# Will this change to a Trainium2 kernel pass its check?

The kernel runs 4 model parts in a row (lintf, samvit, mingru, tinystar) on the 8 cores of one Trainium2 chip. It is written with Tile and Bass and kept as a source tree under src/, which a build step joins into one file. The check builds it, runs it in the instruction-level simulator with the race detector on, and compares the outputs with a reference. The source before the change passes.

## The change

~~~diff
--- a/src/common/stream.py
+++ b/src/common/stream.py
@@ -28,9 +28,6 @@
     def unpark(self, *names):
         for name in names:
             self.issue(self.parked.pop(name))
-    def aside(self, lane, dst, src, ready):
-        lane.after(ready)
-        return self.load([(dst, src)], lane.engine)
     def hold(self, mark):
         if mark is not None:
             self.nc.sync.wait_ge(mark.sem, mark.count)
--- a/src/schedule.py
+++ b/src/schedule.py
@@ -55,28 +55,28 @@
             nc.gpsimd.remote_dma_hostgen_rebase()
             k, mine = l_attend.stage(p)
             states = exchange.gather(p, "states", t("l.states"), t("l.mine").rearrange("p j f -> p (j f)"), mine)
-            p.stream.through("s.wv", after=states.here)
+            p.stream.through("s.wq", after=states.here)
             y = l_mlp.stage(p, l_mix.stage(p, k, states))
             s_attend.ahead(p)
             s_attend.prepare(p)
             warm.spin(p, 0, 4)
             rows = exchange.swap(p, "rows", t("l.pair")[:, 0, :], t("l.pair")[:, 1, :], y)
-            p.stream.through("s.down0", after=rows.here)
+            p.stream.through("s.up2", after=rows.here)
             qk, v = s_attend.stage(p, side, [y, rows.there])
             folds = m_windows.prepare(p)
             mT = s_scores.stage(p, qk, v)
             heads = exchange.swap(p, "heads", t("s.other"), t("s.mT").rearrange("p j r -> p (j r)"), mT)
-            p.stream.through("m.gate0", after=heads.here)
+            p.stream.through("m.wo1", after=heads.here)
             s_mlp.early(p, mT)
             part = s_mlp.stage(p, heads)
             exchange.to_first(p, "y0", [(slots.by_rank(p.gathered["y0"]), t("l.pair")[:, 1, :])], None)
             halves = exchange.scatter(p, "halves", t("s.halves"), t("s.part"), part, "R (m S j) c -> S (R m j) c", m=4, j=4)
-            p.stream.through("m.up0", after=halves.here)
+            p.stream.through("m.gate1", after=halves.here)
             doubled = t_keys.double(p)
             t_keys.turn(p, range(0, 5), (6, 7, 4, 5), doubled)
             piece, y1 = m_windows.stage(p, folds, halves.there)
             pieces = exchange.gather(p, "pieces", t("m.pieces"), t("m.piece").rearrange("p k r -> p (k r)"), piece)
-            p.stream.through("m.down0", after=pieces.here)
+            p.stream.through("m.up1", after=pieces.here)
             ready = ahead(p)
             t_keys.turn(p, range(5, 8), (4, 5, 6, 7), doubled)
             warm.spin(p, 1, 4)
--- a/src/tinystar/attend.py
+++ b/src/tinystar/attend.py
@@ -1,8 +1,9 @@
-from src.common.isa import ALU, FN, X, XY
+from src.common.isa import ALU, FN, XY
 from src.common.turn import bf16
 from src.tinystar import config as C
+from src.tinystar.query import keep_values, new_values
 from src.tinystar.residual import early
-SIZES = (384, 321)
+ODD = 321
 MIX = 3
 def scores(p, g, q, k):
     t, pair = p.t, p.pairs[1 + g]
@@ -11,15 +12,14 @@
         for half in range(2):
             lo = 64 * half
             lane = p.pe.after(q, k, p.bank[2 + 2 * g].free, p.bank[3 + 2 * g].free)
-            last = s == 3 and half == 1
-            m = (lane if last else lane.quiet).matmul(pair[out, half, 0:384], t("t.qq")[lo : lo + 64, b, :], t("t.kT")[lo : lo + 64, b, :, :].rearrange("p i n -> p (i n)"), start=True, stop=True)
-    return m
+            lane.quiet.matmul(pair[out, half, 0:384], t("t.qq")[lo : lo + 64, b, :], t("t.kT")[lo : lo + 64, b, :, :].rearrange("p i n -> p (i n)"), start=True, stop=True)
+    ones = t("ident")[0:1, 0:1].to_broadcast([1, 128])
+    return p.pe.after(p.voids).matmul(pair[:, 1, ODD:384], ones, t("t.void"), start=False, stop=True, skip_group_check=True)
 def highest(p, g, m):
     return p.dve.after(m).tensor_reduce(p.t("t.top")[:, g : g + 1], p.pairs[1 + g][:, :, 0:384], XY, ALU.max, negate=True)
 def raised(p, g, top):
     t, pair = p.t, p.pairs[1 + g]
-    for half, n in enumerate(SIZES):
-        m = p.act.after(top, p.zeros).activation(t("t.pr")[:, g, half, 0:n], pair[:, half, 0:n], FN.Exp, bias=t("t.top")[:, g : g + 1], accum_out=t("t.tot")[:, g, half : half + 1])
+    m = p.act.after(top).activation(t("t.pr")[:, g, :, :], pair[:, :, 0:384], FN.Exp, bias=t("t.top")[:, g : g + 1], accum_out=t("t.tot")[:, g : g + 1])
     p.bank[2 + 2 * g].free = p.bank[3 + 2 * g].free = m
     return m
 def weights(p, g, m):
@@ -31,15 +31,15 @@
         k = (lane if j == 5 else lane.quiet).transpose(dst[:, j, :], t("t.pr")[:, g, j % 2, a : a + 128], t("ident"))
     bank.free = p.dve.after(k).tensor_copy(t("t.prT")[:, g, :, :], dst)
     return bank.free
-def values(p, g, m, v):
+def values(p, g, m, v, blocks):
     t, out = p.t, p.bank[MIX].ap[:, 64 * g : 64 * g + 64]
-    for j in range(6):
+    for j in blocks:
         n = 128 if j < 5 else 65
         for s in range(C.PER_GROUP):
             b, rows = C.PER_GROUP * g + s, slice(C.PAD * s, C.PAD * s + C.PAD)
             lane = p.pe.after(m, p.stream.mark("t.vn"), v if j == 5 else None, p.bank[MIX].free)
-            last = j == 5 and s == 3
-            r = (lane if last else lane.quiet).matmul(out[rows, :], t("t.prT")[:n, g, j, rows], t("t.vn")[:n, b, j, :], start=j == 0, stop=j == 5)
+            last = j == 5 and s == 3 and g == C.GROUPS - 1
+            r = (lane if last else lane.quiet).matmul(out[rows, :], t("t.prT")[:n, g, j, rows], t("t.vn")[:n, b, j, :], start=j == 0, stop=j == 5, skip_group_check=True)
     return r
 def collected(p, m, inv):
     t, bank = p.t, p.bank[0]
@@ -58,14 +58,17 @@
 def stage(p, q, k, v):
     groups = range(C.GROUPS)
     raw = [scores(p, g, q, k) for g in groups]
+    new = new_values(p, v)
     tops = [highest(p, g, raw[g]) for g in groups]
     marks = [raised(p, g, tops[g]) for g in groups]
+    kept = [keep_values(p, part) for part in new]
     by_keys = [weights(p, 0, marks[0])]
     for g in groups:
         if g < 2:
             by_keys.append(weights(p, g + 1, marks[g + 1]))
-        m = values(p, g, by_keys[g], v)
+        values(p, g, by_keys[g], None, range(5))
+    for g in groups:
+        m = values(p, g, None, kept, (5,))
     early(p)
-    d = p.dve.after(marks[-1]).tensor_reduce(p.t("t.inv"), p.t("t.tot"), X, ALU.add)
-    return collected(p, m, p.dve.after(d).reciprocal(p.t("t.inv"), p.t("t.inv")))
+    return collected(p, m, p.dve.after(marks[-1]).reciprocal(p.t("t.inv"), p.t("t.tot")))
 
--- a/src/tinystar/config.py
+++ b/src/tinystar/config.py
@@ -2,6 +2,7 @@
 SCALE = 0.125
 SEQS = 12
 TOTAL = 96
+VOID = -32768.0
 GROUPS, PER_GROUP, PAD = 3, 4, 32
 GAIN_A, BIAS_A, GAIN_M, BIAS_M = range(4)
 TILES_A, TILES_M = 0, 24
--- a/src/tinystar/plan.py
+++ b/src/tinystar/plan.py
@@ -14,6 +14,7 @@
         ("t.rows", (4, 768), BF16),
         ("t.eighth", (2, 768), BF16),
         ("t.pick", (12, 96), F32),
+        ("t.void", (1, 63), BF16),
     ]),
     *pack("w4", 0, (FIRST, A), [
         ("t.kn", (128, 12, 6, 64), BF16),
@@ -39,7 +40,7 @@
         ("t.yT", (128, 6, 12), BF16),
         ("t.vnew", (12, 64), BF16),
         ("t.top", (128, 3), F32),
-        ("t.tot", (128, 3, 2), F32),
+        ("t.tot", (128, 3), F32),
         ("t.inv", (128, 3), F32),
         ("t.mix", (128, 3, 64), BF16),
         ("t.mT", (128, 6, 12), BF16),
--- a/src/tinystar/query.py
+++ b/src/tinystar/query.py
@@ -13,11 +13,12 @@
     p.bias_q = pool.after(m).tensor_scalar(bias, bias, C.SCALE, None, ALU.mult)
     pool.tensor_copy(t("t.swap")[:, 0:64], t("ident")[:, 64:128])
     pool.tensor_copy(t("t.swap")[:, 64:128], t("ident")[:, 0:64])
+    p.voids = pool.memset(t("t.void"), C.VOID)
     pool.after(p.stream.mark("t.pick")).tensor_copy(t("t.sel"), t("t.pick"))
 def prepare(p, free):
     pool, t = p.pool.after(free), p.t
     roots(p)
-    p.zeros = [pool.memset(t("t.qq"), 0.0), pool.memset(t("t.pr")[:, :, 1, 320:384], 0.0)]
+    p.zeros = pool.memset(t("t.qq"), 0.0)
 def affine(p, out, src, tiles, gain, bias, mark):
     four = p.t("t.cols")[:, tiles : tiles + 24].rearrange("p (k v) -> p k v", v=4)
     column = lambda v: four[:, :, v : v + 1].to_broadcast([128, 6, B])
@@ -64,5 +65,20 @@
     steps = rows_by(t("t.hT"), t("t.wv"), slice(0, 64)) + [bias_row(p, t("t.rows"), C.ROW_V, slice(0, 64), B)]
     v = chain(p, vb.ap[:B, 0:64], steps, [hT, vb.free, p.stream.mark("t.wv")])
     vb.free = p.act.after(v).copy(t("t.vnew"), vb.ap[:B, 0:64])
-    return p.stream.aside(p.act, t("t.vn")[64:65, :, 5, :], t("t.vnew"), [vb.free, p.stream.mark("t.vn")])
+    return vb.free
+def new_values(p, v):
+    t, marks = p.t, []
+    for bank, seqs in ((0, range(0, 8)), (1, range(8, B))):
+        for b in seqs:
+            lane = p.pe.after(v, p.bank[bank].free)
+            out = p.bank[bank].ap[64:65, (b % 8) * 64 : (b % 8) * 64 + 64]
+            m = (lane if b == seqs[-1] else lane.quiet).matmul(out, t("ident")[:B, b : b + 1], t("t.vnew"), start=True, stop=True)
+        marks.append((bank, seqs, m))
+    return marks
+def keep_values(p, part):
+    bank, seqs, m = part
+    src = p.bank[bank].ap[64:65, 0 : 64 * len(seqs)].rearrange("p (b e) -> p b e", e=64)
+    dst = p.t("t.vn")[64:65, seqs[0] : seqs[-1] + 1, 5, :]
+    p.bank[bank].free = p.act.after(m, p.stream.mark("t.vn")).copy(dst, src)
+    return p.bank[bank].free
 
~~~

## Review

The diff rewrites src/tinystar/attend.py: one Exp over both halves, a rank-one matmul of t.void, and values split into blocks 0 to 4 and block 5. Starting from that hunk, which banks do scores, weights, values and collected use, and which waits guard them before the change?

~~~text
$ cat -n src/tinystar/attend.py | sed -n '1,75p'
1	from src.common.isa import ALU, FN, X, XY
2	from src.common.turn import bf16
3	from src.tinystar import config as C
4	from src.tinystar.residual import early
5	SIZES = (384, 321)
6	MIX = 3
7	def scores(p, g, q, k):
8	    t, pair = p.t, p.pairs[1 + g]
9	    for s in range(C.PER_GROUP):
10	        b, out = C.PER_GROUP * g + s, slice(C.PAD * s, C.PAD * s + C.PAD)
11	        for half in range(2):
12	            lo = 64 * half
13	            lane = p.pe.after(q, k, p.bank[2 + 2 * g].free, p.bank[3 + 2 * g].free)
14	            last = s == 3 and half == 1
15	            m = (lane if last else lane.quiet).matmul(pair[out, half, 0:384], t("t.qq")[lo : lo + 64, b, :], t("t.kT")[lo : lo + 64, b, :, :].rearrange("p i n -> p (i n)"), start=True, stop=True)
16	    return m
17	def highest(p, g, m):
18	    return p.dve.after(m).tensor_reduce(p.t("t.top")[:, g : g + 1], p.pairs[1 + g][:, :, 0:384], XY, ALU.max, negate=True)
19	def raised(p, g, top):
20	    t, pair = p.t, p.pairs[1 + g]
21	    for half, n in enumerate(SIZES):
22	        m = p.act.after(top, p.zeros).activation(t("t.pr")[:, g, half, 0:n], pair[:, half, 0:n], FN.Exp, bias=t("t.top")[:, g : g + 1], accum_out=t("t.tot")[:, g, half : half + 1])
23	    p.bank[2 + 2 * g].free = p.bank[3 + 2 * g].free = m
24	    return m
25	def weights(p, g, m):
26	    t, bank = p.t, p.bank[2 + 2 * g]
27	    dst = bf16(bank)[:, 0:768].rearrange("p (j r) -> p j r", j=6)
28	    for j in range(6):
29	        lane = p.pe.after(m, bank.free)
30	        a = (j // 2) * 128
31	        k = (lane if j == 5 else lane.quiet).transpose(dst[:, j, :], t("t.pr")[:, g, j % 2, a : a + 128], t("ident"))
32	    bank.free = p.dve.after(k).tensor_copy(t("t.prT")[:, g, :, :], dst)
33	    return bank.free
34	def values(p, g, m, v):
35	    t, out = p.t, p.bank[MIX].ap[:, 64 * g : 64 * g + 64]
36	    for j in range(6):
37	        n = 128 if j < 5 else 65
38	        for s in range(C.PER_GROUP):
39	            b, rows = C.PER_GROUP * g + s, slice(C.PAD * s, C.PAD * s + C.PAD)
40	            lane = p.pe.after(m, p.stream.mark("t.vn"), v if j == 5 else None, p.bank[MIX].free)
41	            last = j == 5 and s == 3
42	            r = (lane if last else lane.quiet).matmul(out[rows, :], t("t.prT")[:n, g, j, rows], t("t.vn")[:n, b, j, :], start=j == 0, stop=j == 5)
43	    return r
44	def collected(p, m, inv):
45	    t, bank = p.t, p.bank[0]
46	    src = p.bank[MIX].ap[:, 0:192].rearrange("p (g e) -> p g e", g=3)
47	    d = p.dve.after(m, inv).tensor_tensor(t("t.mix"), src, t("t.inv").rearrange("p (g a) -> p g a", a=1).to_broadcast([128, 3, 64]), ALU.mult)
48	    p.bank[MIX].free = d
49	    dst = bf16(bank)[0:64, 0:384]
50	    for g in range(C.GROUPS):
51	        lane = p.pe.after(d, bank.free)
52	        k = (lane if g == 2 else lane.quiet).transpose(dst[:, 128 * g : 128 * g + 128], t("t.mix")[:, g, :], t("ident"))
53	    by_seq = dst.rearrange("p (b r) -> p b r", r=C.PAD)
54	    for par in range(2):
55	        d = p.dve.after(k).tensor_copy(t("t.mT")[64 * par : 64 * par + 64, :, :], by_seq[:, :, 6 * par : 6 * par + 6].rearrange("p b j -> p j b"))
56	    bank.free = d
57	    return d
58	def stage(p, q, k, v):
59	    groups = range(C.GROUPS)
60	    raw = [scores(p, g, q, k) for g in groups]
61	    tops = [highest(p, g, raw[g]) for g in groups]
62	    marks = [raised(p, g, tops[g]) for g in groups]
63	    by_keys = [weights(p, 0, marks[0])]
64	    for g in groups:
65	        if g < 2:
66	            by_keys.append(weights(p, g + 1, marks[g + 1]))
67	        m = values(p, g, by_keys[g], v)
68	    early(p)
69	    d = p.dve.after(marks[-1]).tensor_reduce(p.t("t.inv"), p.t("t.tot"), X, ALU.add)
70	    return collected(p, m, p.dve.after(d).reciprocal(p.t("t.inv"), p.t("t.inv")))
~~~

Banks printed: group g scores lie in banks 2+2g and 3+2g, values accumulate in bank 3, collected uses bank 0, which new_values now also writes. Next, from the query.py hunk: what do vnew, zeros and bank marks wait on, and which tiles do they touch?

~~~text
$ cat -n src/tinystar/query.py | sed -n '1,70p'
1	from src.common.isa import ALU, FN
2	from src.common.mm import bias_col, bias_row, chain, cols_by, rows_by
3	from src.common.norm import centred, roots, statistics
4	from src.common.turn import bf16
5	from src.common.vectors import JOINED, REPEATED, SIX, columns, hidden
6	from src.tinystar import config as C
7	B = C.SEQS
8	def ahead(p):
9	    t, pool = p.t, p.pool
10	    parts = [(t("t.wide"), JOINED), (t("t.wide"), SIX), (t("t.tall"), [slice(0, 128)]), (t("t.bias"), hidden(3))]
11	    m = columns(p, t("t.cols"), parts, 3, p.stream.mark("t.vec"), p.act)
12	    bias = t("t.cols")[:, C.BIAS_Q : C.BIAS_Q + 6]
13	    p.bias_q = pool.after(m).tensor_scalar(bias, bias, C.SCALE, None, ALU.mult)
14	    pool.tensor_copy(t("t.swap")[:, 0:64], t("ident")[:, 64:128])
15	    pool.tensor_copy(t("t.swap")[:, 64:128], t("ident")[:, 0:64])
16	    pool.after(p.stream.mark("t.pick")).tensor_copy(t("t.sel"), t("t.pick"))
17	def prepare(p, free):
18	    pool, t = p.pool.after(free), p.t
19	    roots(p)
20	    p.zeros = [pool.memset(t("t.qq"), 0.0), pool.memset(t("t.pr")[:, :, 1, 320:384], 0.0)]
21	def affine(p, out, src, tiles, gain, bias, mark):
22	    four = p.t("t.cols")[:, tiles : tiles + 24].rearrange("p (k v) -> p k v", v=4)
23	    column = lambda v: four[:, :, v : v + 1].to_broadcast([128, 6, B])
24	    m = p.dve.after(mark).tensor_tensor(p.t("t.hf"), src, column(gain), ALU.mult)
25	    return p.dve.after(m).tensor_tensor(out, p.t("t.hf"), column(bias), ALU.add)
26	def turned(p, xn, tiles, bank, mark):
27	    dst = bf16(p.bank[bank])[:, 0 : 6 * B]
28	    for n, s in enumerate(tiles):
29	        lane = p.pe.after(mark, p.bank[bank].free)
30	        m = (lane if n == 5 else lane.quiet).transpose(dst[:, n * B : n * B + B], xn[:, s], p.t("ident")[:B, :B])
31	    return m, dst.rearrange("p (k r) -> p k r", k=6)
32	def stage(p, y2):
33	    t, cols = p.t, p.t("t.cols")
34	    x = t("m.y2")[:B, :]
35	    root = statistics(p, x, C.CHUNKS, t("stat"), t("mean"), t("root")[:, 0:1], C.EPS, y2)
36	    xn = centred(p, t("t.xn")[:, 0:512], x, t("mean"), t("root")[:, 0:1], root)
37	    m, src = turned(p, t("t.xn")[:, 0:512], REPEATED, 0, xn)
38	    hT = affine(p, t("t.hT"), src, C.TILES_A, C.GAIN_A, C.BIAS_A, m)
39	    p.bank[0].free = hT
40	    p.doubled = p.dve.after(p.stream.mark("t.wk")).tensor_copy(t("t.wk")[:, :, 1, :], t("t.wk")[:, :, 0, :])
41	    q, qb = None, p.bank[1]
42	    for j in range(6):
43	        q = chain(p, qb.ap[:, j * B : j * B + B], cols_by(t("t.hT"), t("t.wq"), slice(j * 128, j * 128 + 128)), [hT, p.stream.mark("t.wq")])
44	    out = qb.ap[:, 0 : 6 * B].rearrange("p (k r) -> p k r", k=6)
45	    bias = cols[:, C.BIAS_Q : C.BIAS_Q + 6].rearrange("p (k a) -> p k a", a=1).to_broadcast([128, 6, B])
46	    q = p.dve.after(q, p.bias_q).scalar_tensor_tensor(t("t.qT"), out, C.SCALE, bias, ALU.mult, ALU.add)
47	    s = chain(p, p.bank[0].ap[:, 0 : 6 * B], [(t("t.swap"), t("t.qT").rearrange("p k r -> p (k r)"))], [q, p.bank[0].free])
48	    swapped = p.bank[0].ap[:, 0 : 6 * B].rearrange("p (k r) -> p k r", k=6)
49	    marks = []
50	    for lo, even, odd in ((0, t("t.qT"), swapped), (64, swapped, t("t.qT"))):
51	        for first, src in ((0, even), (6, odd)):
52	            dst, part = t("t.qq")[lo : lo + 64, :, first : first + 6], src[lo : lo + 64, :, :].rearrange("p k r -> p r k")
53	            marks.append(p.act.after(s, p.zeros).copy(dst, part) if src is swapped else p.dve.after(s, p.zeros).tensor_copy(dst, part))
54	    p.bank[0].free = marks
55	    return marks, new_key(p, hT), new_rows(p, hT)
56	def new_key(p, hT):
57	    t, kb = p.t, p.bank[2]
58	    wk = t("t.wk").rearrange("p k a e -> p k (a e)")
59	    k = chain(p, kb.ap[:, 0:B], cols_by(t("t.hT"), wk, slice(0, 128)) + [bias_col(p, t("t.rows"), C.ROW_K, slice(0, 128), B)], [hT, p.doubled])
60	    kb.free = p.act.after(k).copy(t("t.kT")[64:128, :, 2, 64], kb.ap[64:128, 0:B])
61	    return kb.free
62	def new_rows(p, hT):
63	    t, vb = p.t, p.bank[3]
64	    steps = rows_by(t("t.hT"), t("t.wv"), slice(0, 64)) + [bias_row(p, t("t.rows"), C.ROW_V, slice(0, 64), B)]
65	    v = chain(p, vb.ap[:B, 0:64], steps, [hT, vb.free, p.stream.mark("t.wv")])
66	    vb.free = p.act.after(v).copy(t("t.vnew"), vb.ap[:B, 0:64])
67	    return p.stream.aside(p.act, t("t.vn")[64:65, :, 5, :], t("t.vnew"), [vb.free, p.stream.mark("t.vn")])
~~~

That printed that PE waits for q at line 47, after line 46 read bank 1, and that bank 0 free carries marks. Hazards open: t.void placement, bank 0 and 1 reuse, open groups in bank 3, stream order with aside gone. The stream.py hunk removes aside: how do load, through and mark count and order?

~~~text
$ cat -n src/common/stream.py | sed -n '1,75p'
1	from src.common.isa import F32
2	from src.common.lanes import Mark
3	RING = 32
4	IN_FLIGHT = 4_000_000
5	LARGE = 60_000
6	class Batch:
7	    def __init__(self, name, loads, queue="sync"):
8	        self.name, self.loads, self.queue = name, loads, queue
9	class Stream:
10	    def __init__(self, program):
11	        self.nc = program.nc
12	        self.ring = [program.tc.alloc_semaphore(f"load{i}") for i in range(RING)]
13	        self.order, self.issued, self.parked = [], 0, {}
14	        self.begin()
15	    def begin(self):
16	        self.count, self.live, self.done, self.flying = [0] * RING, {}, [], []
17	    def add(self, batches):
18	        self.order += batches
19	    def through(self, name, after=None):
20	        self.hold(after)
21	        while True:
22	            batch = self.order.pop(0)
23	            self.issue(batch)
24	            if batch.name == name:
25	                return
26	    def park(self, batches):
27	        self.parked |= {b.name: b for b in batches}
28	    def unpark(self, *names):
29	        for name in names:
30	            self.issue(self.parked.pop(name))
31	    def aside(self, lane, dst, src, ready):
32	        lane.after(ready)
33	        return self.load([(dst, src)], lane.engine)
34	    def hold(self, mark):
35	        if mark is not None:
36	            self.nc.sync.wait_ge(mark.sem, mark.count)
37	    def issue(self, batch):
38	        large = size_of(batch.loads[0][0]) >= LARGE
39	        groups = [[load] for load in batch.loads] if large else [batch.loads]
40	        self.live[batch.name] = [self.load(group, getattr(self.nc, batch.queue)) for group in groups]
41	    def load(self, loads, engine):
42	        slot = self.issued % RING
43	        self.issued += 1
44	        if self.count[slot]:
45	            engine.wait_ge(self.ring[slot], self.count[slot])
46	        self.count[slot] += 16 * len(loads)
47	        mark = Mark(self.ring[slot], self.count[slot])
48	        if engine is self.nc.sync:
49	            self.make_room(sum(size_of(dst) for dst, _ in loads), mark)
50	        for dst, src in loads:
51	            engine.dma_start(out=dst, in_=src).then_inc(self.ring[slot], 16)
52	        self.done += [(mark, dst) for dst, _ in loads]
53	        return mark
54	    def make_room(self, size, mark):
55	        while self.flying and sum(n for n, _ in self.flying) + size > IN_FLIGHT:
56	            _, oldest = self.flying.pop(0)
57	            self.nc.sync.wait_ge(oldest.sem, oldest.count)
58	        self.flying.append((size, mark))
59	    def mark(self, *names):
60	        return [self.live.get(n) for n in names]
61	    def finish(self, done):
62	        for mark, ap in self.done:
63	            t = ap.tensor
64	            done.setdefault((mark.sem, mark.count), []).append(t[tuple(slice(None) for _ in t.shape)])
65	def size_of(ap):
66	    n = 4 if ap.dtype == F32 else 2
67	    for k in ap.shape:
68	        n *= k
69	    return n
~~~

The diff adds t.void to a list in src/tinystar/plan.py and shrinks t.tot there; the placement of both is not yet shown. Which packs hold t.void, t.pick, t.vn, t.pr and t.vnew, at which start and for which span of steps?

~~~text
$ cat -n src/tinystar/plan.py | sed -n '1,75p'
1	from src.common.arena import pack
2	from src.common.isa import BF16, F32
3	FIRST, A, M, S = "l_attend", "t_attend", "t_mlp", "t_sum"
4	PLAN = [
5	    *pack("const", 4608, ("s_attend", S), [
6	        ("t.wide", (4, 768), BF16),
7	        ("t.cols", (128, 60), F32),
8	        ("t.tall", (6, 128), BF16),
9	        ("t.sel", (12, 96), BF16),
10	        ("t.swap", (128, 128), BF16),
11	    ]),
12	    *pack("const", 15616, (FIRST, S), [
13	        ("t.bias", (1, 384), BF16),
14	        ("t.rows", (4, 768), BF16),
15	        ("t.eighth", (2, 768), BF16),
16	        ("t.pick", (12, 96), F32),
17	    ]),
18	    *pack("w4", 0, (FIRST, A), [
19	        ("t.kn", (128, 12, 6, 64), BF16),
20	        ("t.vn", (128, 12, 6, 64), BF16),
21	    ]),
22	    *pack("w4", 18432, ("s_mlp", A), [("t.kT", (128, 12, 3, 128), BF16)]),
23	    *pack("w1", 36864, ("s_attend", A), [
24	        ("t.wq", (128, 6, 768), BF16),
25	        ("t.wk", (128, 6, 2, 64), BF16),
26	        ("t.wv", (128, 6, 64), BF16),
27	    ]),
28	    *pack("w2", 20480, ("m_scan", S), [
29	        ("t.wo", (128, 6, 768), BF16),
30	        ("t.up", (128, 6, 384), BF16),
31	        ("t.down", (128, 3, 768), BF16),
32	    ]),
33	    *pack("act", 2048, (A, S), [
34	        ("t.xn", (12, 768), BF16),
35	        ("t.hT", (128, 6, 12), BF16),
36	        ("t.hf", (128, 6, 12), F32),
37	        ("t.qT", (128, 6, 12), BF16),
38	        ("t.qq", (128, 12, 32), BF16),
39	        ("t.yT", (128, 6, 12), BF16),
40	        ("t.vnew", (12, 64), BF16),
41	        ("t.top", (128, 3), F32),
42	        ("t.tot", (128, 3, 2), F32),
43	        ("t.inv", (128, 3), F32),
44	        ("t.mix", (128, 3, 64), BF16),
45	        ("t.mT", (128, 6, 12), BF16),
46	        ("t.h2T", (128, 6, 12), BF16),
47	        ("t.x1", (12, 768), BF16),
48	        ("t.hid", (128, 3, 96), BF16),
49	    ]),
50	    *pack("w2", 0, (A, S), [
51	        ("t.pr", (128, 3, 2, 384), BF16),
52	        ("t.prT", (128, 3, 6, 128), BF16),
53	    ]),
54	    *pack("w2", 9216, (M, S), [
55	        ("t.part", (96, 768), BF16),
56	        ("t.y", (96, 96), BF16),
57	    ]),
58	]
~~~

t.void follows bias, rows, eighth and pick, that is 15616 + 768 + 1536 + 1536 + 384 = 19840, plus 126 bytes if pack adds no padding. Stream lines 13 and 41 to 47 showed a shared counter issued modulo 32. How does pack round, and how does the arena order owners of shared bytes?

~~~text
$ cat -n src/common/arena.py | sed -n '1,75p'
1	from concourse import mybir
2	from src.common.isa import BF16, F32
3	STAGES = ("l_attend", "l_mlp", "s_attend", "s_mlp", "m_scan", "m_gates", "m_mlp", "t_attend", "t_mlp", "t_sum")
4	SIZES = {
5	    "const": 19968,
6	    "w1": 49152,
7	    "w2": 61440,
8	    "w3": 11264,
9	    "w4": 27648,
10	    "recv": 17664,
11	    "act": 22528,
12	}
13	START = {}
14	for _name, _size in SIZES.items():
15	    START[_name] = sum(SIZES[k] for k in START)
16	TOTAL = sum(SIZES.values())
17	WIDTH = {BF16: 2, F32: 4}
18	def pack(region, start, span, items):
19	    out, at = [], start
20	    for name, shape, dtype in items:
21	        free = WIDTH[dtype]
22	        for n in shape[1:]:
23	            free *= n
24	        out.append((name, START[region] + at, free, shape, dtype, (STAGES.index(span[0]), STAGES.index(span[1]))))
25	        at += (free + 31) // 32 * 32
26	    assert at <= SIZES[region], f"{region}: {at} bytes packed, {SIZES[region]} in the region"
27	    return out
28	def check(plan):
29	    assert len({p[0] for p in plan}) == len(plan), "two tensors of one name"
30	    for i, (a, at, n, _, _, span) in enumerate(plan):
31	        for b, bt, m, _, _, other in plan[:i]:
32	            if at < bt + m and bt < at + n and span[0] <= other[1] and other[0] <= span[1]:
33	                raise AssertionError(f"{a} and {b} share bytes in one stage")
34	class Arena:
35	    def __init__(self, tc, plan, stack):
36	        check(plan)
37	        nc = self.nc = tc.nc
38	        base = (nc.sbuf_base + 63) // 64 * 64
39	        pad = base - nc.sbuf_base
40	        stack.enter_context(nc.sbuf_tensor("arena", [128, TOTAL + pad], mybir.dt.uint8))
41	        self.plan = {p[0]: p for p in plan}
42	        self.base, self.placed = base, {}
43	        self.pairs = [stack.enter_context(nc.psum_tensor(f"pair{i}", [128, 2, 512], F32)) for i in range(4)]
44	    def ap(self, name):
45	        if name not in self.placed:
46	            _, at, _, shape, dtype, _ = self.plan[name]
47	            self.placed[name] = self.nc.alloc_sbuf_tensor_at(name, list(shape), dtype, offset=self.base + at)
48	        t = self.placed[name]
49	        return t[tuple(slice(None) for _ in shape_of(t))]
50	def shape_of(t):
51	    return t.shape
~~~

The stage spans of the const lists in plan.py were printed, not the neighbours of t.void in other files. Which lists over all of src lie in const or act, and where are zeros and bank marks set, so that byte 19840 and bank reuse can be decided?

~~~text
$ grep -rnE 'pack\("(const|act|w2)"|"(const|act)"|p\.zeros|voids|\.bank =|\.pairs =|bank\[[01]\]|def (quiet|after|early)|free = ' src
src/tinystar/query.py:20:    p.zeros = [pool.memset(t("t.qq"), 0.0), pool.memset(t("t.pr")[:, :, 1, 320:384], 0.0)]
src/tinystar/query.py:39:    p.bank[0].free = hT
src/tinystar/query.py:41:    q, qb = None, p.bank[1]
src/tinystar/query.py:47:    s = chain(p, p.bank[0].ap[:, 0 : 6 * B], [(t("t.swap"), t("t.qT").rearrange("p k r -> p (k r)"))], [q, p.bank[0].free])
src/tinystar/query.py:48:    swapped = p.bank[0].ap[:, 0 : 6 * B].rearrange("p (k r) -> p k r", k=6)
src/tinystar/query.py:53:            marks.append(p.act.after(s, p.zeros).copy(dst, part) if src is swapped else p.dve.after(s, p.zeros).tensor_copy(dst, part))
src/tinystar/query.py:54:    p.bank[0].free = marks
src/tinystar/query.py:60:    kb.free = p.act.after(k).copy(t("t.kT")[64:128, :, 2, 64], kb.ap[64:128, 0:B])
src/tinystar/query.py:66:    vb.free = p.act.after(v).copy(t("t.vnew"), vb.ap[:B, 0:64])
src/tinystar/total.py:4:    t, n, bank = p.t, C.TOTAL, p.bank[0]
src/tinystar/mlp.py:12:    m = turned_product(p, p.bank[1], t("t.wo"), [(k, t("t.mT")[:, k, :]) for k in range(6)], B, 6, [mT, p.stream.mark("t.wo")], onto=True)
src/tinystar/mlp.py:13:    m = p.dve.after(m).tensor_copy(t("t.yT"), p.bank[1].ap[:, 0 : 6 * B].rearrange("p (k r) -> p k r", k=6))
src/tinystar/mlp.py:24:    p.bank[4].free = p.bank[5].free = p.act.after(xn).copy(t("t.x1"), row)
src/tinystar/plan.py:5:    *pack("const", 4608, ("s_attend", S), [
src/tinystar/plan.py:12:    *pack("const", 15616, (FIRST, S), [
src/tinystar/plan.py:28:    *pack("w2", 20480, ("m_scan", S), [
src/tinystar/plan.py:33:    *pack("act", 2048, (A, S), [
src/tinystar/plan.py:50:    *pack("w2", 0, (A, S), [
src/tinystar/plan.py:54:    *pack("w2", 9216, (M, S), [
src/tinystar/loads.py:17:    out = np.zeros((8, 12, 96), np.float32)
src/tinystar/attend.py:22:        m = p.act.after(top, p.zeros).activation(t("t.pr")[:, g, half, 0:n], pair[:, half, 0:n], FN.Exp, bias=t("t.top")[:, g : g + 1], accum_out=t("t.tot")[:, g, half : half + 1])
src/tinystar/attend.py:23:    p.bank[2 + 2 * g].free = p.bank[3 + 2 * g].free = m
src/tinystar/attend.py:32:    bank.free = p.dve.after(k).tensor_copy(t("t.prT")[:, g, :, :], dst)
src/tinystar/attend.py:45:    t, bank = p.t, p.bank[0]
src/tinystar/attend.py:48:    p.bank[MIX].free = d
src/tinystar/attend.py:56:    bank.free = d
src/tinystar/residual.py:8:def early(p):
src/tinystar/keys.py:12:        bank.free = p.dve.after(m).tensor_copy(out, dst) if n % 2 else p.act.after(m).copy(out, dst)
src/samvit/mlp.py:12:def early(p, mT):
src/samvit/mlp.py:37:        p.bank[bank].free = m
src/samvit/mlp.py:41:    p.bank[2 * RESIDUAL].free = p.bank[2 * RESIDUAL + 1].free = xh
src/samvit/mlp.py:55:        m = p.bank[4 + c].free = p.dve.after(m, xh).tensor_tensor(t("s.part")[:, C.COLS[c]], out, t("s.xh")[:, C.COLS[c]], ALU.add)
src/samvit/plan.py:5:    *pack("const", 7360, (FIRST, M), [
src/samvit/plan.py:13:    *pack("w2", 0, (FIRST, M), [
src/samvit/plan.py:23:    *pack("act", 0, (A, M), [
src/samvit/plan.py:28:    *pack("act", 4096, (A, M), [
src/samvit/plan.py:38:    *pack("act", 11392, (A, M), [
src/samvit/scores.py:19:    bank.free = m
src/samvit/scores.py:37:    bank.free = m
src/samvit/attend.py:36:        p.bank[bank].free = m
(77 lines in all)
~~~

Pack rounds to 32 bytes, so t.void ends at 19840 + 128 = 19968, the exact size of const, and check refuses shared bytes in one stage; t.tot keeps its 32 bytes. The listing also showed tinystar/mlp.py line 12 accumulating onto bank 1. Does early in residual.py write bank 1 without waiting for keep_values?

~~~text
$ cat -n src/tinystar/residual.py | sed -n '1,50p'
1	from src.common.mm import bias_col
2	from src.tinystar import config as C
3	B = C.SEQS
4	PAIR, TURNED = 2, 1
5	TILES = [slice(j * 128, j * 128 + 128) for j in (0, 1, 2, 3, 0, 1)]
6	def banks(p, rows):
7	    return [p.pairs[PAIR][:rows, 0, :], p.pairs[PAIR][:rows, 1, 0:256]]
8	def early(p):
9	    t, bank = p.t, p.bank[TURNED]
10	    for j, cols in enumerate(TILES):
11	        out = bank.ap[:, j * B : (j + 1) * B]
12	        bias = bias_col(p, t("t.rows"), C.ROW_O, slice(j * 128, j * 128 + 128), B)
13	        for a, b in ((t("m.y2")[:B, cols], t("ident")[:B, :B]), bias):
14	            lane = p.pe.after(bank.free)
15	            start = j == 0 and b is not bias[1]
16	            m = (lane if j == 5 and b is bias[1] else lane.quiet).matmul(out, a, b, start=start, stop=True, skip_group_check=True)
17	    return m
~~~

The arena names the pairs of banks at line 43, each pair two halves of 512 F32. What does the program make of them, with which views for pairs and bank?

~~~text
$ cat -n src/common/program.py | sed -n '1,60p'
1	from contextlib import contextmanager
2	from src.common.arena import Arena
3	from src.common.lanes import EPOCH, Lane
4	from src.common.stream import Stream
5	class Bank:
6	    def __init__(self, ap):
7	        self.ap, self.free = ap, None
8	class Program:
9	    def __init__(self, tc, ins, outs, plan, stack):
10	        self.tc, self.nc = tc, tc.nc
11	        nc = tc.nc
12	        self.ins = {k: v[tuple(slice(None) for _ in v.shape)] for k, v in ins.items()}
13	        self.outs = [v[:, :] for v in outs]
14	        engines = dict(pe=nc.tensor, act=nc.scalar, dve=nc.vector, pool=nc.gpsimd)
15	        self.lanes = {k: Lane(k, e, tc.alloc_semaphore("lane_" + k)) for k, e in engines.items()}
16	        self.pe, self.act, self.dve, self.pool = (self.lanes[k] for k in engines)
17	        self.arena = Arena(tc, plan, stack)
18	        self.pairs = self.arena.pairs
19	        self.bank = [Bank(self.pairs[i // 2][:, i % 2, :]) for i in range(8)]
20	        self.stream = Stream(self)
21	        self.entered = False
22	    def t(self, name):
23	        return self.arena.ap(name)
24	    @contextmanager
25	    def section(self, name):
26	        done = {}
27	        EPOCH[0] += 1
28	        with self.tc.tile_critical(name=name, done=done):
29	            for lane in self.lanes.values():
30	                lane.begin()
31	            for bank in self.bank:
32	                bank.free = None
33	            self.stream.begin()
34	            self.foreign = []
35	            yield
36	            self.stream.finish(done)
37	            for sem, count, ap in self.foreign:
38	                done.setdefault((sem, count), []).append(whole(ap))
39	            for lane in self.lanes.values():
40	                assert lane.covered, f"{name}: the last instructions of {lane.name} raise nothing"
41	                if lane.count:
42	                    done.setdefault((lane.sem, lane.count), []).extend(whole(a) for a in lane.touched.values())
43	def whole(ap):
44	    t = ap.tensor
45	    return t[tuple(slice(None) for _ in t.shape)]
~~~

stream.py line 2 imports Mark from src/common/lanes.py, and voids, kept and the quiet matmuls all pass through after. How does after flatten lists, skip None, and does quiet leave out the semaphore increment that a reader needs?

~~~text
$ cat -n src/common/lanes.py | sed -n '1,80p'
1	EPOCH = [0]
2	class Mark:
3	    def __init__(self, sem, count):
4	        self.sem, self.count, self.epoch = sem, count, EPOCH[0]
5	class Quiet:
6	    def __init__(self, lane):
7	        self.lane = lane
8	    def __getattr__(self, op):
9	        return lambda *args, **how: self.lane.issue(op, False, args, how)
10	class Lane:
11	    def __init__(self, name, engine, sem):
12	        self.name, self.engine, self.sem = name, engine, sem
13	        self.quiet = Quiet(self)
14	        self.begin()
15	    def begin(self):
16	        self.count, self.covered, self.seen, self.touched = 0, True, {}, {}
17	    def after(self, *marks):
18	        for m in marks:
19	            if isinstance(m, (list, tuple)):
20	                self.after(*m)
21	            elif m is not None and m.epoch == EPOCH[0] and self.seen.get(id(m.sem), 0) < m.count:
22	                self.engine.wait_ge(m.sem, m.count)
23	                self.seen[id(m.sem)] = m.count
24	        return self
25	    def issue(self, op, marked, args, how):
26	        for a in (*args, *how.values()):
27	            tensor = getattr(a, "tensor", None)
28	            if tensor is not None and tensor.name not in self.touched:
29	                self.touched[tensor.name] = a
30	        inst = getattr(self.engine, op)(*args, **how)
31	        self.covered = marked
32	        if not marked:
33	            return None
34	        inst.then_inc(self.sem, 1)
35	        self.count += 1
36	        return Mark(self.sem, self.count)
37	    def __getattr__(self, op):
38	        return lambda *args, **how: self.issue(op, True, args, how)
~~~

residual.py waits on bank 1 free at line 14, and lanes.py flattens lists and keeps waits by epoch, so reuse of bank 1 by early is closed. Line 15 starts one group for a whole bank. With groups left open in bank 3, does a start on columns 64 to 127 mark columns 0 to 63 for overwriting?

~~~text
$ grep -rnE 'skip_group_check|pending.?zero|zero.?region|has_written|accumulation group|start=True' lib/concourse
(library or docs, not printed)
~~~

lib/concourse/kernels/einsum.py lines 599 and 600 say that a start clears the written flags, not the data, across the 2 KB bank, which puts groups 0 and 1 at risk. The schedule hunk moves the loads behind each through: which order of batches in src decides what is issued when?

~~~text
$ grep -rnE 'Batch\(|stream\.(add|through|park|unpark|aside)|def (batches|loads|ahead)|\("[smt]\.(wq|wk|wv|wo1|up[0-9]|down[0-9]|gate[0-9])"' src
src/tinystar/query.py:8:def ahead(p):
src/tinystar/query.py:40:    p.doubled = p.dve.after(p.stream.mark("t.wk")).tensor_copy(t("t.wk")[:, :, 1, :], t("t.wk")[:, :, 0, :])
src/tinystar/query.py:43:        q = chain(p, qb.ap[:, j * B : j * B + B], cols_by(t("t.hT"), t("t.wq"), slice(j * 128, j * 128 + 128)), [hT, p.stream.mark("t.wq")])
src/tinystar/query.py:58:    wk = t("t.wk").rearrange("p k a e -> p k (a e)")
src/tinystar/query.py:64:    steps = rows_by(t("t.hT"), t("t.wv"), slice(0, 64)) + [bias_row(p, t("t.rows"), C.ROW_V, slice(0, 64), B)]
src/tinystar/query.py:65:    v = chain(p, vb.ap[:B, 0:64], steps, [hT, vb.free, p.stream.mark("t.wv")])
src/tinystar/query.py:67:    return p.stream.aside(p.act, t("t.vn")[64:65, :, 5, :], t("t.vnew"), [vb.free, p.stream.mark("t.vn")])
src/tinystar/plan.py:24:        ("t.wq", (128, 6, 768), BF16),
src/tinystar/plan.py:25:        ("t.wk", (128, 6, 2, 64), BF16),
src/tinystar/plan.py:26:        ("t.wv", (128, 6, 64), BF16),
src/tinystar/loads.py:22:def batches(p, core):
src/tinystar/loads.py:25:    plain = lambda name, src: Batch("t." + name, [(t("t." + name), i(src).rearrange("(k p) n -> p k n", p=128))])
src/tinystar/loads.py:29:        Batch("t.vec", wide_loads([i(n) for n in C.WIDE], t("t.wide")) + tall_loads([i(n) for n in C.TALL], t("t.tall")) + wide_loads([i("b_up")], t("t.bias")) + [
src/tinystar/loads.py:38:        Batch("t.pick", [(t("t.pick"), table[bass.ds(core, 1), :, :].rearrange("a i n -> (a i) n"))]),
src/tinystar/loads.py:39:        Batch("t.kn", cache(p, core, "k", t("t.kn"))),
src/tinystar/loads.py:41:    values = [Batch("t.vn", cache(p, core, "v", t("t.vn")))]
src/tinystar/loads.py:42:    first = [Batch("t.wq", split(t("t.wq"), "w_q")), Batch("t.wk", split(t("t.wk")[:, :, 0, :], "w_k")), Batch("t.wv", split(t("t.wv"), "w_v"))]
src/tinystar/loads.py:43:    return small, keys, values, first, [plain("wo", "w_o"), Batch("t.up", [(t("t.up"), tiled(i("w_up")))]), Batch("t.down", [(t("t.down"), tiled(i("w_down")))])]
src/samvit/mlp.py:45:    p.stream.unpark("m.vec", "t.vec")
src/samvit/mlp.py:49:    hid = up_gelu(p, t("s.hid"), t("s.h2T"), t("s.up"), t("s.cols"), C.BIAS_UP, (0, 1, 6, 7), h2, [p.stream.mark("s.up0", "s.up1", "s.up2")] * 3)
src/samvit/plan.py:14:        ("s.wq", (128, 6, 384), BF16),
src/samvit/plan.py:15:        ("s.wk", (128, 6, 384), BF16),
src/samvit/plan.py:16:        ("s.wv", (128, 6, 384), BF16),
src/samvit/loads.py:5:def batches(p, core):
src/samvit/loads.py:7:    w = lambda name, src: Batch("s." + name, list(zip((t("s." + name)[:, 0:4, :], t("s." + name)[:, 4:6, :]), tiled(i(src), joined=True))))
src/samvit/loads.py:13:        Batch("s.vec", wide_loads([i(n) for n in C.WIDE], t("s.wide")) + tall_loads([i(n) for n in C.TALL], t("s.tall")) + wide_loads([i("b_up")], t("s.bias")), "scalar"),
src/samvit/loads.py:14:        Batch("s.rows", wide_loads([i(n) for n in C.ROWS], t("s.rows")), "scalar"),
src/samvit/loads.py:17:        Batch("s.hank", [(t("s.hank"), bass.AP(i("pos_bias").tensor, 384, [[1, 32], [1023, 6], [1, 224]]))]),
src/samvit/loads.py:21:        Batch("s.own", [(t("s.own"), pick(half))]),
src/samvit/loads.py:22:        Batch("s.far", [(t("s.far"), pick(1 - half))]),
src/samvit/loads.py:23:        *[Batch(f"s.up{c}", pieces(t("s.up"), up, 2 * c, 2 * c + 2, 1)) for c in range(3)],
src/samvit/loads.py:26:        *[Batch(f"s.down{c}", pieces(t("s.down"), down, 6 * c, 6 * c + 6, 2)) for c in range(2)],
src/samvit/attend.py:11:def ahead(p):
src/samvit/attend.py:46:        q = chain(p, qb.ap[:, 0:128], cols_by(t("s.hT"), t("s.wq"), s), [hT, p.stream.mark("s.wq"), qb.free])
src/samvit/attend.py:48:        k = chain(p, kb.ap[:, 0:128], cols_by(t("s.hT"), t("s.wk"), s), [p.stream.mark("s.wk"), kb.free])
src/samvit/attend.py:51:    v = chain(p, vb.ap[:, 0:384], rows_by(t("s.hT"), t("s.wv"), slice(0, 384)) + [bias_row(p, t("s.rows"), C.ROW_V, slice(0, 384), 128)], [p.stream.mark("s.wv", "s.rows"), vb.free])
src/schedule.py:34:        p.stream.park(small)
src/schedule.py:36:        p.stream.add(batches)
src/schedule.py:37:def ahead(p):
src/schedule.py:46:        p.stream.add(l_loads.batches(p))
(64 lines in all)
~~~

That listed the batches s.up0 to s.up2 (src/samvit/loads.py line 23), s.wq, s.wk and s.wv as tiles and marks, and src/schedule.py lines 34, 36 and 46 as places that park or add batches, but not the joined order. In schedule.py, which order results, and does each moved through still come before the stage that reads those loads?

~~~text
$ cat -n src/schedule.py | sed -n '22,98p'
22	from src.tinystar import keys as t_keys
23	from src.tinystar import loads as t_loads
24	from src.tinystar import mlp as t_mlp
25	from src.tinystar import plan as t_plan
26	from src.tinystar import query as t_query
27	from src.tinystar import total as t_total
28	PLAN = [*consts.PLAN, *slots.PLAN, *l_plan.PLAN, *s_plan.PLAN, *m_plan.PLAN, *t_plan.PLAN]
29	def fill(p, core):
30	    s_small, first, second = s_loads.batches(p, core)
31	    m_small, own, gate, up, down = m_loads.batches(p)
32	    t_small, keys, values, t_first, t_late = t_loads.batches(p, core)
33	    for small in (s_small, m_small, t_small):
34	        p.stream.park(small)
35	    for batches in (first, second, own[:3], keys, own[3:], gate, up, down, t_first, values, t_late):
36	        p.stream.add(batches)
37	def ahead(p):
38	    ready = m_scan.ahead(p)
39	    t_query.ahead(p)
40	    p.dve.after(p.stream.mark("t.vec")).tensor_scalar(p.t("t.eighth"), p.t("t.rows")[0:2, :], 0.125, None, ALU.mult)
41	    return ready
42	def run(tc, ins, outs):
43	    with ExitStack() as stack, tc.manual_schedule():
44	        p = Program(tc, ins, outs, PLAN, stack)
45	        t, nc = p.t, p.nc
46	        p.stream.add(l_loads.batches(p))
47	        side = nc.vector.snap(nc.vector.partition_id() // 4)
48	        p.gathered = slots.gathered(p)
49	        with p.section("stack"):
50	            p.stream.through("l.rows2")
51	            core = nc.sync.partition_id()
52	            fill(p, core)
53	            norm.roots(p)
54	            consts.make(p)
55	            nc.gpsimd.remote_dma_hostgen_rebase()
56	            k, mine = l_attend.stage(p)
57	            states = exchange.gather(p, "states", t("l.states"), t("l.mine").rearrange("p j f -> p (j f)"), mine)
58	            p.stream.through("s.wv", after=states.here)
59	            y = l_mlp.stage(p, l_mix.stage(p, k, states))
60	            s_attend.ahead(p)
61	            s_attend.prepare(p)
62	            warm.spin(p, 0, 4)
63	            rows = exchange.swap(p, "rows", t("l.pair")[:, 0, :], t("l.pair")[:, 1, :], y)
64	            p.stream.through("s.down0", after=rows.here)
65	            qk, v = s_attend.stage(p, side, [y, rows.there])
66	            folds = m_windows.prepare(p)
67	            mT = s_scores.stage(p, qk, v)
68	            heads = exchange.swap(p, "heads", t("s.other"), t("s.mT").rearrange("p j r -> p (j r)"), mT)
69	            p.stream.through("m.gate0", after=heads.here)
70	            s_mlp.early(p, mT)
71	            part = s_mlp.stage(p, heads)
72	            exchange.to_first(p, "y0", [(slots.by_rank(p.gathered["y0"]), t("l.pair")[:, 1, :])], None)
73	            halves = exchange.scatter(p, "halves", t("s.halves"), t("s.part"), part, "R (m S j) c -> S (R m j) c", m=4, j=4)
74	            p.stream.through("m.up0", after=halves.here)
75	            doubled = t_keys.double(p)
76	            t_keys.turn(p, range(0, 5), (6, 7, 4, 5), doubled)
77	            piece, y1 = m_windows.stage(p, folds, halves.there)
78	            pieces = exchange.gather(p, "pieces", t("m.pieces"), t("m.piece").rearrange("p k r -> p (k r)"), piece)
79	            p.stream.through("m.down0", after=pieces.here)
80	            ready = ahead(p)
81	            t_keys.turn(p, range(5, 8), (4, 5, 6, 7), doubled)
82	            warm.spin(p, 1, 4)
83	            g = m_scan.stage(p, pieces, ready)
84	            norm.roots(p)
85	            trail = exchange.scatter(p, "trail", t("m.gT"), t("m.g"), g)
86	            p.stream.through("t.vn", after=trail.here)
87	            m_mlp.early(p)
88	            t_keys.turn(p, range(8, 12), (3, 4, 5, 6), doubled)
89	            warm.spin(p, 1, 3)
90	            y2 = m_mlp.stage(p, trail)
91	            t_query.prepare(p, pieces.here)
92	            q, k, v = t_query.stage(p, y2)
93	            exchange.to_first(p, "y1y2", [(slots.by_fours(p.gathered["y1"]), t("m.y1")), (slots.by_fours(p.gathered["y2"]), t("m.y2"))], [y1, y2])
94	            mT = t_attend.stage(p, q, k, v)
95	            h2 = t_mlp.project(p, mT)
96	            h2s = exchange.gather(p, "h2s", t("t.h2s"), t("t.h2T").rearrange("p k r -> p (k r)"), h2)
97	            warm.spin(p, 6, 10)
98	            part = t_mlp.stage(p, h2s)
~~~

schedule.py showed lines 35 and 36 as the queue order, and the through at line 64 before s_attend.stage at line 65, but not the batch lists of samvit and the m stages in full, so that order stays partly open. Bank 3 decides: do groups 0 and 1 keep blocks 0 to 4 once later groups start there?

## Verdict

1. The change adds t.void to scores, takes one Exp over both halves, moves the new value row from a DMA to matmuls, and delays block 5 of each group until all three groups have done blocks 0 to 4.
2. t.void ends at 15616 + 768 + 1536 + 1536 + 384 + 128 = 19968, the size of const; arena.check refuses overlaps in one stage. Closed.
3. Bank reuse: new_values waits on bank 0 free; PE waited for q at query.py line 47 after bank 1 was read. early waits on bank 1 free (residual.py line 14), collected on bank 0 free (attend.py line 51). Lane.after flattens lists. Closed.
4. t.pr lost its memset; Exp now writes all 384 columns of both halves, after top. The sum by accum_out over two free axes was not opened and stays open.
5. Stream: the throughs move, and s_attend still follows its own; the full batch order was not read, so this stays open with low weight.
6. Heaviest risk: program.py line 19 makes bank 3 one 512-column F32 bank, and attend.py line 35 puts all three groups there, on the same partitions. einsum.py lines 599 and 600 say a start clears the written flags of the whole bank; residual.py line 15 relies on that. Before, each group ended before the next start. Now the starts of groups 1 and 2 clear the flags of open groups, so block 5 of groups 0 and 1 overwrites blocks 0 to 4 instead of adding. skip_group_check silences the complaint. Likely result: wrong values.

Forecast: wrong values.

## The check

~~~text
tile_stack_lintf_samvit_mingru_tinystar.py: 46 modules, 1614 lines
Relative error of output 0 in the simulator: 2.729e-03
Relative error of output 1 in the simulator: 4.136e-03
Relative error of output 2 in the simulator: 5.175e-03
Relative error of output 3 in the simulator: 8.643e-02
E   AssertionError: relative error 8.643088e-02 > 2e-2 in output 3
E   assert 0.08643087717909909 < 0.02
1 failed
~~~

## Finding the cause

The run answered the bank 3 question in part: output 3 has relative error 8.643e-02 against a limit of 2e-2, while outputs 0 to 2 stay within it. In the changed src/tinystar/attend.py, how do the start flag and block order of values and stage stand now?

~~~text
$ cat -n src/tinystar/attend.py | sed -n '7,75p'
7	MIX = 3
8	def scores(p, g, q, k):
9	    t, pair = p.t, p.pairs[1 + g]
10	    for s in range(C.PER_GROUP):
11	        b, out = C.PER_GROUP * g + s, slice(C.PAD * s, C.PAD * s + C.PAD)
12	        for half in range(2):
13	            lo = 64 * half
14	            lane = p.pe.after(q, k, p.bank[2 + 2 * g].free, p.bank[3 + 2 * g].free)
15	            lane.quiet.matmul(pair[out, half, 0:384], t("t.qq")[lo : lo + 64, b, :], t("t.kT")[lo : lo + 64, b, :, :].rearrange("p i n -> p (i n)"), start=True, stop=True)
16	    ones = t("ident")[0:1, 0:1].to_broadcast([1, 128])
17	    return p.pe.after(p.voids).matmul(pair[:, 1, ODD:384], ones, t("t.void"), start=False, stop=True, skip_group_check=True)
18	def highest(p, g, m):
19	    return p.dve.after(m).tensor_reduce(p.t("t.top")[:, g : g + 1], p.pairs[1 + g][:, :, 0:384], XY, ALU.max, negate=True)
20	def raised(p, g, top):
21	    t, pair = p.t, p.pairs[1 + g]
22	    m = p.act.after(top).activation(t("t.pr")[:, g, :, :], pair[:, :, 0:384], FN.Exp, bias=t("t.top")[:, g : g + 1], accum_out=t("t.tot")[:, g : g + 1])
23	    p.bank[2 + 2 * g].free = p.bank[3 + 2 * g].free = m
24	    return m
25	def weights(p, g, m):
26	    t, bank = p.t, p.bank[2 + 2 * g]
27	    dst = bf16(bank)[:, 0:768].rearrange("p (j r) -> p j r", j=6)
28	    for j in range(6):
29	        lane = p.pe.after(m, bank.free)
30	        a = (j // 2) * 128
31	        k = (lane if j == 5 else lane.quiet).transpose(dst[:, j, :], t("t.pr")[:, g, j % 2, a : a + 128], t("ident"))
32	    bank.free = p.dve.after(k).tensor_copy(t("t.prT")[:, g, :, :], dst)
33	    return bank.free
34	def values(p, g, m, v, blocks):
35	    t, out = p.t, p.bank[MIX].ap[:, 64 * g : 64 * g + 64]
36	    for j in blocks:
37	        n = 128 if j < 5 else 65
38	        for s in range(C.PER_GROUP):
39	            b, rows = C.PER_GROUP * g + s, slice(C.PAD * s, C.PAD * s + C.PAD)
40	            lane = p.pe.after(m, p.stream.mark("t.vn"), v if j == 5 else None, p.bank[MIX].free)
41	            last = j == 5 and s == 3 and g == C.GROUPS - 1
42	            r = (lane if last else lane.quiet).matmul(out[rows, :], t("t.prT")[:n, g, j, rows], t("t.vn")[:n, b, j, :], start=j == 0, stop=j == 5, skip_group_check=True)
43	    return r
44	def collected(p, m, inv):
45	    t, bank = p.t, p.bank[0]
46	    src = p.bank[MIX].ap[:, 0:192].rearrange("p (g e) -> p g e", g=3)
47	    d = p.dve.after(m, inv).tensor_tensor(t("t.mix"), src, t("t.inv").rearrange("p (g a) -> p g a", a=1).to_broadcast([128, 3, 64]), ALU.mult)
48	    p.bank[MIX].free = d
49	    dst = bf16(bank)[0:64, 0:384]
50	    for g in range(C.GROUPS):
51	        lane = p.pe.after(d, bank.free)
52	        k = (lane if g == 2 else lane.quiet).transpose(dst[:, 128 * g : 128 * g + 128], t("t.mix")[:, g, :], t("ident"))
53	    by_seq = dst.rearrange("p (b r) -> p b r", r=C.PAD)
54	    for par in range(2):
55	        d = p.dve.after(k).tensor_copy(t("t.mT")[64 * par : 64 * par + 64, :, :], by_seq[:, :, 6 * par : 6 * par + 6].rearrange("p b j -> p j b"))
56	    bank.free = d
57	    return d
58	def stage(p, q, k, v):
59	    groups = range(C.GROUPS)
60	    raw = [scores(p, g, q, k) for g in groups]
61	    new = new_values(p, v)
62	    tops = [highest(p, g, raw[g]) for g in groups]
63	    marks = [raised(p, g, tops[g]) for g in groups]
64	    kept = [keep_values(p, part) for part in new]
65	    by_keys = [weights(p, 0, marks[0])]
66	    for g in groups:
67	        if g < 2:
68	            by_keys.append(weights(p, g + 1, marks[g + 1]))
69	        values(p, g, by_keys[g], None, range(5))
70	    for g in groups:
71	        m = values(p, g, None, kept, (5,))
72	    early(p)
73	    return collected(p, m, p.dve.after(marks[-1]).reciprocal(p.t("t.inv"), p.t("t.tot")))
~~~

In attend.py the question is the start flag at j equal to 0 for each group. Earlier, the search pointed to lib/concourse/kernels/einsum.py lines 599 and 600 and 718 to 739. Do these lines say what a later write without start does to columns whose flags are cleared, and on which rows?

~~~text
$ cat -n lib/concourse/kernels/einsum.py | sed -n '594,610p'
(library or docs, not printed)
~~~

The search pointed to lib/concourse/kernels/einsum.py lines 718 to 739 for one group per bank and row block with the group check skipped. Does that code start a bank once per row block and let the other column slices ride on the cleared flags?

~~~text
$ cat -n lib/concourse/kernels/einsum.py | sed -n '714,744p'
(library or docs, not printed)
~~~

The einsum lines bear on the flags in PSUM; two other points stayed open in the verdict, the full batch order and the sum of Exp over two free axes into one column. Do the pages or the library say how accum_out reduces an input of more than one free axis?

~~~text
$ grep -rnE 'accum_out|has_written|accumulation flag|start flag|start=' docs
(library or docs, not printed)
~~~

The lines read settle the question: a start clears the written flags of one bank on the partition quadrants written, and einsum.py line 731 starts only the first slice of a bank. The sum of accum_out over two axes was not shown. Does one start per quadrant, in group 0, bring output 3 within 2e-2?

The message names output 3 with relative error 8.643e-02 against 2e-2. In values, line 42 of src/tinystar/attend.py starts with start=j == 0 for each group, all into bank 3 on the same four quadrants of 32 rows. The change made stage, lines 66 to 71, issue blocks 0 to 4 of groups 0, 1 and 2 before any block 5. The start of group 1 clears the written flags of the open columns 0 to 63, and the start of group 2 those of columns 64 to 127. Block 5 of groups 0 and 1 then overwrites their partial sums; group 2 still adds. Before the change, each group finished before the next start. skip_group_check=True, added in the same line, lets this run without a message.

~~~diff
--- a/src/tinystar/attend.py
+++ b/src/tinystar/attend.py
@@ -39,7 +39,7 @@
             b, rows = C.PER_GROUP * g + s, slice(C.PAD * s, C.PAD * s + C.PAD)
             lane = p.pe.after(m, p.stream.mark("t.vn"), v if j == 5 else None, p.bank[MIX].free)
             last = j == 5 and s == 3 and g == C.GROUPS - 1
-            r = (lane if last else lane.quiet).matmul(out[rows, :], t("t.prT")[:n, g, j, rows], t("t.vn")[:n, b, j, :], start=j == 0, stop=j == 5, skip_group_check=True)
+            r = (lane if last else lane.quiet).matmul(out[rows, :], t("t.prT")[:n, g, j, rows], t("t.vn")[:n, b, j, :], start=j == 0 and g == 0, stop=j == 5, skip_group_check=True)
     return r
 def collected(p, m, inv):
     t, bank = p.t, p.bank[0]
~~~

The check likely passes: group 0 clears the flags of each quadrant once, the first blocks of groups 1 and 2 overwrite their own clear columns, and each block 5 adds. Output 3 likely falls below 2e-2, and outputs 0 to 2 likely stay as they were.

~~~text
tile_stack_lintf_samvit_mingru_tinystar.py: 46 modules, 1614 lines
Relative error of output 0 in the simulator: 2.729e-03
Relative error of output 1 in the simulator: 4.136e-03
Relative error of output 2 in the simulator: 5.175e-03
Relative error of output 3 in the simulator: 6.219e-03
1 passed
~~~

## Why

In the changed src/tinystar/attend.py, values puts three groups in separate columns of bank 3 on the same four 32-row quadrants, and stage issues blocks 0 to 4 of every group before any block 5. Per docs/trainium-docs/memories/02-psum.md, on TRN2 a start=True matmul clears the written flags, not the data, of the 2 KiB bank holding its output, on the quadrants it writes; a later start=False matmul overwrites where the flag is clear. Thus block 5 of groups 0 and 1 overwrote their partial sums. Output 3 had error 8.643e-02; adding only "and g == 0" to the start condition gave 6.219e-03 and a pass. The runs do not separate groups 0 and 1. Output 3 failed where a start in bank 3 fell on quadrants in which another value group had begun and still lacked a block, and held where none did.

Read before the verdict: src/tinystar/attend.py:1-75, src/tinystar/query.py:1-70, src/common/stream.py:1-75, src/tinystar/plan.py:1-75, src/common/arena.py:1-75, src/tinystar/residual.py:1-50, src/common/program.py:1-60, src/common/lanes.py:1-80, src/schedule.py:22-98.
